# Will this change to a Trainium2 kernel pass its check?

The kernel runs 3 model parts in a row (lintf, moonenc, read2) on the 8 cores of one Trainium2 chip. It is written with Tile and Bass and kept as a source tree under src/, which a build step joins into one file. The check builds it, runs it in the instruction-level simulator with the race detector on, and compares the outputs with a reference. The source before the change passes.

## The change

~~~diff
--- a/src/common/arena.py
+++ b/src/common/arena.py
@@ -20,7 +20,7 @@
     "lintf.mix": (0, 1, 0),
     "lintf.project": (0, 1), "lintf.norm2": (2, 3),
     "lintf.up": (0, 1, 2, 3, 4, 5, 6, 7), "lintf.down": (0, 1, 2, 3),
-    "lintf.finish": (0, 1),
+    "lintf.finish": 0, "lintf.rest": (1, 6),
     "moon.angles": 5, "moon.norm": (7, 5), "moon.k_q": (0, 2), "moon.v": (4, 5), "moon.heads": (3, 6),
     "moon.scores": (0, 1),
     "moon.rows": 4, "moon.by_token": 7, "moon.weights": (5, 6),
--- a/src/lintf/config.py
+++ b/src/lintf/config.py
@@ -6,4 +6,5 @@
 HEADS, HEAD = 2, 64
 OWN = 96
 UP = 512
+FIRST, HALF = 416, 304
 
--- a/src/lintf/finish.py
+++ b/src/lintf/finish.py
@@ -1,31 +1,28 @@
 from src.common.arena import PSUM
 from src.common.core import Alu, counts, touch, whole
 from src.common.products import product, row_of_ones
-from src.lintf.config import OWN
-BANKS = PSUM["lintf.finish"]
-def total(k, t, c):
-    cols = slice(512 * c, 512 * c + 512)
-    parts = [(k.const.ident[:OWN, :OWN], t.part[:, r, cols]) for r in range(8)]
-    return product(k, k.banks[BANKS[c]][:OWN, :], [row_of_ones(k, OWN, k.const.b_mdown[:, cols]), *parts])
-def add(k, t, c):
-    return k.nc.vector.tensor_tensor(t.y0[c][:], k.banks[BANKS[c]][:OWN, :], t.res[:, 512 * c:512 * c + 512], op=Alu.add)
-def run(k, t, c):
+from src.lintf.config import FIRST, HALF, OWN
+BANK = PSUM["lintf.finish"]
+def columns(c, h):
+    if c == 0:
+        return slice(0, FIRST), slice(0, FIRST)
+    return slice(FIRST + HALF * h, FIRST + HALF * h + HALF), slice(HALF * h, HALF * h + HALF)
+def total(k, t, c, h, bank):
+    cols, mine = columns(c, h)
+    parts = [(k.const.ident[:OWN, :OWN], t.part[c][:, r, mine]) for r in range(8)]
+    return product(k, k.banks[bank][:OWN, :mine.stop - mine.start], [row_of_ones(k, OWN, k.const.b_mdown[:, cols]), *parts])
+def add(k, t, c, h, bank):
+    cols, mine = columns(c, h)
+    return k.nc.vector.tensor_tensor(t.y0[c][:, mine], k.banks[bank][:OWN, :mine.stop - mine.start], t.res[:, cols], op=Alu.add)
+def first(k, t):
     done = {}
-    with k.tc.tile_critical(name=f"lintf_finish{c}", done=done):
-        touch(k.nc.vector, t.y0[c])
-        total(k, t, c).then_inc(k.mm, 1)
-        if c == 0:
-            k.nc.tensor.nop().then_inc(k.pace, 1)
+    with k.tc.tile_critical(name="lintf_finish", done=done):
+        touch(k.nc.vector, t.y0[0])
+        total(k, t, 0, 0, BANK).then_inc(k.mm, 1)
+        k.nc.tensor.nop().then_inc(k.pace, 1)
         k.nc.vector.wait_ge(k.mm, 1)
-        add(k, t, c).then_inc(k.mm_d, 1)
+        add(k, t, 0, 0, BANK).then_inc(k.mm_d, 1)
         counts(done, (k.mm, 1))
-        done[(k.mm_d, 1)] = [t.y0[c], t.part, t.res, k.const.ones, k.const.b_mdown, k.const.ident, k.banks[BANKS[c]]]
+        done[(k.mm_d, 1)] = [t.y0[0], t.part[0], t.res, k.const.ones, k.const.b_mdown, k.const.ident, k.banks[BANK]]
         whole(done)
-class Rows:
-    def __init__(self, k, t, x):
-        self.k, self.t, self.x = k, t, x
-    def copy(self):
-        self.k.nc.scalar.copy(self.x[:], self.t.y0[0][:, :416]).then_inc(self.k.e1, 1)
-    def end(self, done):
-        done[(self.k.e1, 1)] = [self.x, self.t.y0[0]]
 
--- a/src/lintf/layer.py
+++ b/src/lintf/layer.py
@@ -2,6 +2,8 @@
 from src.common.core import BF, whole
 from src.lintf import attend, fold, mlp, outproj
 from src.lintf import finish as last
+from src.lintf import rest as other
+from src.lintf.config import FIRST, WIDTH
 def attend_and_share(k, t):
     attend.run(k, t)
     with exchange.open_(k, 1, t.mixA) as cc:
@@ -22,20 +24,27 @@
             exchange.arrived(cc, c, gains[c], t.h2A[c])
         exchange.left(k, cc, 4, 4, *t.h2T)
 def expand_and_share(k, t, idle):
-    with exchange.open_(k, 2, t.part) as cc:
+    with exchange.open_(k, 2, t.part[0]) as cc:
         mlp.run(k, t, idle)
-        gain = 0
-        for i in range(6):
-            gain += exchange.scatter(cc, 0, t.part[16 * i:16 * i + 16], t.yp[i][:], "R (S a) n -> S a R n", sent=1)
-        exchange.arrived(cc, 0, gain, t.part)
-        exchange.left(k, cc, 1, 6, *t.yp)
-def finish(k, t, c):
-    last.run(k, t, c)
-def rows(k, t, x):
-    return last.Rows(k, t, x)
+        send_tiles(k, cc, t.part[0], t.yp)
+def send_tiles(k, cc, part, tiles):
+    gain = 0
+    for i, rows in enumerate(tiles):
+        gain += exchange.scatter(cc, 0, part[16 * i:16 * i + 16], rows[:], "R (S a) n -> S a R n", sent=1)
+    exchange.arrived(cc, 0, gain, part)
+    exchange.left(k, cc, 1, len(tiles), *tiles)
+def finish(k, t):
+    last.first(k, t)
+def rest(k, t, first, x=None):
+    return other.Groups(k, t, first, x)
+def share_rest(k, t):
+    with exchange.open_(k, 2, t.part[1]) as cc:
+        send_tiles(k, cc, t.part[1], t.yq)
+def total(k, t):
+    return other.Total(k, t)
 def keep_rows(k, t):
     rows = k.nc.dram_tensor("y0_mine", [96, 1024], BF)
-    for c in range(2):
-        k.nc.sync.dma_start(out=rows[:, 512 * c:512 * c + 512], in_=t.y0[c][:])
+    for y0, cols in zip(t.y0, (slice(0, FIRST), slice(FIRST, WIDTH))):
+        k.nc.sync.dma_start(out=rows[:, cols], in_=y0[:])
     return rows
 
--- a/src/lintf/mlp.py
+++ b/src/lintf/mlp.py
@@ -2,7 +2,7 @@
 from src.common import warm
 from src.common.core import Act, counts, touch, whole
 from src.common.products import product
-from src.lintf.config import TILES
+from src.lintf.config import FIRST, TILES
 ORDER = (2, 0, 3, 1)
 TURNS = ((2,), (0,), (3, 1))
 def up(k, t, n, turn):
@@ -20,20 +20,17 @@
     src = k.banks[PSUM["lintf.up"][n]][:, :384].rearrange("p (r i a) -> p r i a", r=4, i=TILES)
     dst = t.hidT[:, m, :, 64 * c:64 * c + 64].rearrange("p i (r a) -> p r i a", r=4)
     k.nc.scalar.activation(dst, src, Act.Gelu_apprx_tanh, bias=t.b_up[:, m:m + 1]).then_inc(k.mm_a, 1)
-def down(k, t, n):
-    i, c = n // 2, n % 2
-    if n < 4:
-        k.nc.tensor.wait_ge(k.mm_a, 8)
-    else:
-        k.nc.tensor.wait_ge((k.pv_a, k.pv_d)[c], i - 1)
-    steps = [(t.hidT[:, kk, i, :], t.w_dn[:, kk, 512 * c:512 * c + 512]) for kk in range(4)]
-    product(k, k.banks[PSUM["lintf.down"][n % 4]], steps).then_inc(k.pv, 1)
-def keep(k, t, n):
-    i, c = n // 2, n % 2
-    engine, event = ((k.nc.scalar, k.pv_a), (k.nc.vector, k.pv_d))[c]
-    engine.wait_ge(k.pv, n + 1)
-    copy = engine.tensor_copy if c else engine.copy
-    copy(t.yp[i][:, 512 * c:512 * c + 512], k.banks[PSUM["lintf.down"][n % 4]][:]).then_inc(event, 1)
+def down(k, t, i):
+    k.nc.tensor.wait_ge(k.mm_a, 8)
+    if i >= 4:
+        k.nc.tensor.wait_ge((k.pv_a, k.pv_d)[i % 2], i // 2 - 1)
+    steps = [(t.hidT[:, kk, i, :], t.w_dn[:, kk, :FIRST]) for kk in range(4)]
+    product(k, k.banks[PSUM["lintf.down"][i % 4]][:, :FIRST], steps).then_inc(k.pv, 1)
+def keep(k, t, i):
+    engine, event = ((k.nc.scalar, k.pv_a), (k.nc.vector, k.pv_d))[i % 2]
+    engine.wait_ge(k.pv, i + 1)
+    copy = engine.tensor_copy if i % 2 else engine.copy
+    copy(t.yp[i][:], k.banks[PSUM["lintf.down"][i % 4]][:, :FIRST]).then_inc(event, 1)
 def run(k, t, idle):
     done, b = {}, k.banks
     with k.tc.tile_critical(name="lintf_mlp", done=done):
@@ -47,14 +44,13 @@
                     gelu(k, t, n)
             if turn == 1:
                 k.nc.tensor.nop().then_inc(k.pace, 1)
-        for n in range(2 * TILES):
-            down(k, t, n)
-            keep(k, t, n)
-        counts(done, (k.mm, 8), (k.mm_a, 8), (k.pv, 12))
         for i in range(TILES):
-            done[(k.pv_a, i + 1)] = [t.yp[i]]
-            done[(k.pv_d, i + 1)] = [t.yp[i]]
-        done[(k.pv_a, 6)] += [b[0], b[2]]
-        done[(k.pv_d, 6)] += [*t.h2A, t.w_up, t.b_up, t.hidT, t.w_dn, k.const.ident, *b]
+            down(k, t, i)
+            keep(k, t, i)
+        counts(done, (k.mm, 8), (k.mm_a, 8), (k.pv, 6))
+        for i in range(TILES):
+            done[((k.pv_a, k.pv_d)[i % 2], i // 2 + 1)] = [t.yp[i]]
+        done[(k.pv_a, 3)] += [b[0], b[2]]
+        done[(k.pv_d, 3)] += [*t.h2A, t.w_up, t.b_up, t.hidT, t.w_dn, k.const.ident, *b]
         whole(done)
 
--- a/src/lintf/plan.py
+++ b/src/lintf/plan.py
@@ -19,13 +19,14 @@
         ("w_o", "flip", 0, (128, 8, 1024), BF),
         ("w_up", "flip", 16384, (128, 8, 512), BF),
         ("b_up", "flip", 54272, (128, 4), F32),
-        ("w_dn", "flip", 24576, (128, 4, 1024), BF),
+        ("w_dn", "moon", 54912, (128, 4, 1024), BF),
         *((f"h2A{c}", "flip", 32768 + 3072 * c, (128, 8, 2, 96), BF) for c in range(4)),
-        ("hidT", "flip", 45056, (128, 4, 6, 128), BF),
-        ("part", "flip", 0, (96, 8, 1024), BF),
+        ("hidT", "table", 0, (128, 4, 6, 128), BF),
+        ("part0", "flip", 0, (96, 8, 416), BF), ("part1", "flip", 6656, (96, 8, 608), BF),
         ("sT", "live", 0, (128, 6, 2, 256), BF),
         ("qkT", "live", 6144, (128, 3, 768), BF),
-        *((f"yp{i}", "live", 2048 * i, (128, 1024), BF) for i in range(6)),
+        *((f"yp{i}", "live", 2048 * i, (128, 416), BF) for i in range(6)),
+        *((f"yq{i}", "table", 46080 + 1216 * i, (128, 608), BF) for i in range(6)),
         ("va", "flip", 51200, (128, 6, 2, 65), BF),
         ("mix", "live", 13856, (128, 6, 128), BF),
         ("mixT", "mail", 0, (128, 8, 6, 16), BF),
@@ -33,13 +34,14 @@
         ("res", "live", 13856, (96, 1024), F32),
         *((f"h2T{c}", "mail", 384 * c, (128, 2, 96), BF) for c in range(4)),
         ("h2", "live", 19616, (96, 1024), BF),
-        *((f"y0_{c}", "flip", 16384 + 1024 * c, (96, 512), BF) for c in range(2)),
+        ("y0_0", "flip", 16384, (96, 416), BF), ("y0_1", "flip", 17216, (96, 608), BF),
     ])
     t.x = [getattr(t, f"x{i}") for i in range(6)]
     t.w = [t.w_q, t.w_k, t.w_v]
     t.y0 = [t.y0_0, t.y0_1]
     t.h2A, t.h2T = [t.h2A0, t.h2A1, t.h2A2, t.h2A3], [t.h2T0, t.h2T1, t.h2T2, t.h2T3]
-    t.yp = [getattr(t, f"yp{i}") for i in range(6)]
+    t.yp, t.yq = ([getattr(t, f"{name}{i}") for i in range(6)] for name in ("yp", "yq"))
+    t.part = [t.part0, t.part1]
     return t
 def first_loads(t, ins):
     rows = [(t.g_row, t.g_row[:], ins["lintf_g_a"].rearrange("(o n) -> o n", o=1)), (t.b_row, t.b_row[:], ins["lintf_b_a"].rearrange("(o n) -> o n", o=1))]
--- /dev/null
+++ b/src/lintf/rest.py
@@ -0,0 +1,44 @@
+from src.common.arena import PSUM
+from src.common.core import counts
+from src.common.products import product
+from src.lintf import finish
+from src.lintf.config import FIRST, HALF, TILES
+BANKS = PSUM["lintf.rest"]
+class Groups:
+    def __init__(self, k, t, first, x=None):
+        self.k, self.t, self.first, self.x, self.count = k, t, first, x, TILES
+    def fill(self):
+        k, t = self.k, self.t
+        for m in range(self.count):
+            i, h = divmod(self.first + m, 2)
+            bank, cols = k.banks[BANKS[m % 2]][:, :HALF], slice(FIRST + HALF * h, FIRST + HALF * h + HALF)
+            if m >= 2:
+                k.nc.tensor.wait_ge(k.e3, m - 1)
+            product(k, bank, [(t.hidT[:, kk, i, :], t.w_dn[:, kk, cols]) for kk in range(4)]).then_inc(k.e2, 1)
+            k.nc.scalar.wait_ge(k.e2, m + 1)
+            k.nc.scalar.copy(t.yq[i][:, HALF * h:HALF * h + HALF], bank).then_inc(k.e3, 1)
+    def after(self):
+        if self.x is not None:
+            self.k.nc.scalar.copy(self.x[:], self.t.y0[0][:]).then_inc(self.k.e1, 1)
+    def end(self, done):
+        k, t = self.k, self.t
+        counts(done, (k.e2, self.count))
+        tiles = {(self.first + m) // 2 for m in range(self.count)}
+        done[(k.e3, self.count)] = [t.hidT, t.w_dn, *(t.yq[i] for i in sorted(tiles)), *(k.banks[b] for b in BANKS)]
+        if self.x is not None:
+            done[(k.e1, 1)] = [self.x, t.y0[0]]
+class Total:
+    def __init__(self, k, t):
+        self.k, self.t = k, t
+    def fill(self):
+        for h in range(2):
+            finish.total(self.k, self.t, 1, h, BANKS[h]).then_inc(self.k.e2, 1)
+    def after(self):
+        for h in range(2):
+            self.k.nc.vector.wait_ge(self.k.e2, h + 1)
+            finish.add(self.k, self.t, 1, h, BANKS[h]).then_inc(self.k.e3, 1)
+    def end(self, done):
+        k, t = self.k, self.t
+        counts(done, (k.e2, 2))
+        done[(k.e3, 2)] = [t.y0[1], t.part[1], t.res, k.const.ones, k.const.b_mdown, k.const.ident, *(k.banks[b] for b in BANKS)]
+
--- a/src/moonenc/enter.py
+++ b/src/moonenc/enter.py
@@ -55,7 +55,7 @@
         touch(k.nc.vector, t.h, t.hT, t.turn, t.hd_k, t.out)
         touch(k.nc.scalar, t.hT, t.hd_k, t.out)
         touch(k.nc.gpsimd, k.norm.root)
-        norm.run(k, t, rows[:, :WIDTH], "moonenc_g_a", l, 0, 0, 0, 8 if beside else 12, beside)
+        norm.run(k, t, rows[:, :WIDTH], "moonenc_g_a", l, 0, 0, 0, 12, beside)
         norm.ready(k, 0, 0)
         project(k, t, l, 0)
         project(k, t, l, 1)
--- a/src/moonenc/layer.py
+++ b/src/moonenc/layer.py
@@ -15,8 +15,8 @@
         attend.run(k, t, l, idle)
         gain = exchange.scatter(cc, 0, t.mixA[:], t.mixT[:], "R e S t -> S e R t")
         exchange.arrived(cc, 0, gain, t.mixA)
-def finish(k, t, l, idle):
-    tail.run(k, t, l, idle)
+def finish(k, t, l, idle, beside=None):
+    tail.run(k, t, l, idle, beside)
 def round_rows(k, t):
     k.nc.vector.tensor_copy(t.y1[:], t.x[:])
 
--- a/src/moonenc/mlp.py
+++ b/src/moonenc/mlp.py
@@ -16,9 +16,9 @@
     k.nc.scalar.wait_ge(k.mm, 2 + g)
     k.nc.scalar.activation(t.gT[:, first:last, :].rearrange("p m t -> p (m t)"), k.banks[PSUM["moon.up"][g]][:, :OWN * (last - first)],
                            Act.Gelu_apprx_tanh).then_inc(k.mm_a, 1)
-def run(k, t, l):
+def run(k, t, l, beside):
     nc = k.nc
-    norm.run(k, t, t.x[:], "moonenc_g_m", l, 0, 0, 0, 13)
+    norm.run(k, t, t.x[:], "moonenc_g_m", l, 0, 0, 0, 13, beside)
     norm.ready(k, 0, 0)
     nc.scalar.preload_act_table(Act.Gelu_apprx_tanh)
     for g in range(3):
--- a/src/moonenc/norm.py
+++ b/src/moonenc/norm.py
@@ -8,7 +8,10 @@
     norms.stats(k, 0, x, OWN, EPS)
     norms.shift(k, 0, OWN)
     norms.scale(k, 0, t.h[:], x, OWN, nc.vector)
-    warm.inline(k, PSUM["idle"], idle)
+    if beside:
+        beside.fill()
+    else:
+        warm.inline(k, PSUM["idle"], idle)
     nc.tensor.wait_ge(k.scaled, 1)
     for g in range(2):
         nc.tensor.wait_ge((k.flip_a, k.flip_d)[g], (left_a, left_d)[g])
@@ -20,9 +23,10 @@
             n = 2 * g + j
             put = flips.gain_out(engine, t.hT[:KP, n, :], k.half(BANKS[g])[:KP, j * OWN:(j + 1) * OWN], gains[:KP, n:n + 1])
         put.then_inc((k.flip_a, k.flip_d)[g], 1)
-    warm.inline(k, PSUM["idle"], 2)
     if beside:
-        beside.copy()
+        beside.after()
+    else:
+        warm.inline(k, PSUM["idle"], 2)
 def ready(k, left_a, left_d):
     k.nc.tensor.wait_ge(k.flip_a, left_a + 1)
     k.nc.tensor.wait_ge(k.flip_d, left_d + 1)
--- a/src/moonenc/tail.py
+++ b/src/moonenc/tail.py
@@ -2,7 +2,7 @@
 from src.common.core import counts, touch, whole
 from src.moonenc import mlp, outproj
 from src.moonenc.plan import weight
-def run(k, t, l, idle):
+def run(k, t, l, idle, beside=None):
     done, c, b = {}, k.const, k.banks
     with k.tc.tile_critical(name=f"moon_tail{l}", done=done):
         touch(k.nc.vector, t.x, t.h, t.hT)
@@ -10,12 +10,14 @@
         touch(k.nc.gpsimd, k.norm.root)
         warm.inline(k, 4, idle)
         outproj.run(k, t, l)
-        mlp.run(k, t, l)
+        mlp.run(k, t, l, beside)
         more = norms.finish(k, done, 1)
         counts(done, (k.flip, 2), (k.flip_a, 1), (k.flip_d, 1), (k.mm, 5), (k.mm_a, 3))
         done[(k.mm, 1)] = [weight(t, "w_o", l)]
         done[(k.mm_d, 2)] = [
             t.x, t.h, t.hT, t.mixA, t.gT, *(weight(t, n, l) for n in ("w_up", "w_dn", "b_dn")), c.ident, c.late_f, c.ones, *b, *more,
         ]
+        if beside:
+            beside.end(done)
         whole(done)
 
--- a/src/schedule.py
+++ b/src/schedule.py
@@ -34,29 +34,29 @@
     n = weights.run("load_moon0", n, up0 + dn0 + tables[2:3], pace=1)
     lintf.expand_and_share(k, lt, 10)
     table.run(k, rt, 2)
-    lintf.finish(k, lt, 0)
+    lintf.finish(k, lt)
     n = weights.run("load_table3", n, tables[3:5], pace=2)
-    moonenc.enter_and_share(k, mt, 0, lt.y0[0], lintf.rows(k, lt, mt.x))
+    moonenc.enter_and_share(k, mt, 0, lt.y0[0], lintf.rest(k, lt, 0, mt.x))
     table.run(k, rt, 3)
-    n = weights.run("load_moon1", n, up1 + dn1, pace=3)
+    n = weights.run("load_moon1", n, up1, pace=3)
     moonenc.attend_and_share(k, mt, 0, 4)
-    lintf.finish(k, lt, 1)
+    table.run(k, rt, 4)
+    moonenc.finish(k, mt, 0, 0, lintf.rest(k, lt, 6))
+    lintf.share_rest(k, lt)
+    n = weights.run("load_table5", n, moonenc_plan.qkvo_loads(mt, ins, 1) + dn1 + tables[:2] + tables[5:], pace=4)
+    moonenc.enter_and_share(k, mt, 1, mt.x, lintf.total(k, lt))
     y0 = lintf.keep_rows(k, lt)
-    moonenc.finish(k, mt, 0, 2)
-    n = weights.run("load_table5", n, moonenc_plan.qkvo_loads(mt, ins, 1) + tables[5:] + tables[:2], pace=4)
-    moonenc.enter_and_share(k, mt, 1, mt.x)
-    table.run(k, rt, 4)
+    table.run(k, rt, 0)
     moonenc.attend_and_share(k, mt, 1, 4)
-    table.run(k, rt, 5)
+    table.run(k, rt, 1)
     moonenc.finish(k, mt, 1, 0)
     n = weights.run("load_read", n, read2_plan.mlp_loads(rt, ins), pace=5)
     read2.fold(k, rt)
     read2.enter_and_share(k, rt, mt.x)
     read2.clear(k, rt)
     moonenc.round_rows(k, mt)
-    table.run(k, rt, 0)
     read2.gate_and_share(k, rt)
-    table.run(k, rt, 1)
+    table.run(k, rt, 5)
     read2.sum_and_share(k, rt)
     halves = [(y0[:, 512 * c:512 * c + 512], outs[0][:, 512 * c:512 * c + 512]) for c in range(2)]
     read2.read_and_share(k, rt, halves, (mt.y1[:], outs[1]), 7)
~~~

## Review

The diff gives new bank numbers to lintf.finish and lintf.rest in src/common/arena.py and new offsets in the regions flip, table and moon. This look asks how that file places the regions and the PSUM banks, and which banks the code beside lintf.rest names.

~~~text
$ cat -n src/common/arena.py | sed -n '1,80p'
1	from concourse import mybir
2	BF, F32 = mybir.dt.bfloat16, mybir.dt.float32
3	SIZE = {BF: 2, F32: 4}
4	REGIONS = {
5	    "const": (0, 6400),
6	    "mail": (6400, 3392),
7	    "moon": (9792, 66560),
8	    "table": (76352, 55296),
9	    "flip": (131648, 55296),
10	    "live": (186944, 25888),
11	}
12	TOTAL = 212832
13	BANKS, PAIRED = 8, 4
14	PSUM = {
15	    "lintf.flip": (0, 1),
16	    "lintf.sums": (5, 6, 7, 5),
17	    "lintf.qkv": (2, 3), "lintf.heads": 5,
18	    "lintf.rows": 4,
19	    "lintf.scores": 6, "lintf.state": 7,
20	    "lintf.mix": (0, 1, 0),
21	    "lintf.project": (0, 1), "lintf.norm2": (2, 3),
22	    "lintf.up": (0, 1, 2, 3, 4, 5, 6, 7), "lintf.down": (0, 1, 2, 3),
23	    "lintf.finish": (0, 1),
24	    "moon.angles": 5, "moon.norm": (7, 5), "moon.k_q": (0, 2), "moon.v": (4, 5), "moon.heads": (3, 6),
25	    "moon.scores": (0, 1),
26	    "moon.rows": 4, "moon.by_token": 7, "moon.weights": (5, 6),
27	    "moon.mix": (7, 0, 2),
28	    "moon.project": 0, "moon.up": (1, 2, 3), "moon.down": 4,
29	    "read.enter": 0, "read.gate": 0, "read.roots": (1, 5), "read.hid": 2, "read.down": (3, 4),
30	    "read.logits": (0, 1, 2, 3), "read.flip": (4, 5), "read.out": (6, 7), "read.merge": (0, 4),
31	    "table": (0, 1, 2, 3),
32	    "idle": 6,
33	}
34	class Arena:
35	    def __init__(self, nc):
36	        self.nc, self.base, self.placed = nc, -(-nc.sbuf_base // 32) * 32, {}
37	        self.slab = nc.sbuf_tensor("slab", [128, TOTAL // 4], F32)
38	        self.slab.__enter__()
39	    def close(self):
40	        self.slab.__exit__(None, None, None)
41	    def place(self, name, region, at, shape, dtype):
42	        first, size = REGIONS[region]
43	        need = SIZE[dtype]
44	        for n in shape[1:]:
45	            need *= n
46	        assert at % 32 == 0 and at + need <= size, f"{name}: {at} + {need} bytes in {region} ({size})"
47	        assert name not in self.placed, name
48	        self.placed[name] = self.nc.alloc_sbuf_tensor_at(name, list(shape), dtype, offset=self.base + first + at)
49	        return self.placed[name]
50	    def place_all(self, prefix, rows):
51	        out = type(prefix, (), {})()
52	        for name, region, at, shape, dtype in rows:
53	            setattr(out, name, self.place(f"{prefix}_{name}", region, at, shape, dtype))
54	        return out
~~~

The arena file shows fixed slots and shared PSUM banks: moon.up and moon.scores hold 1, moon.heads holds 6, idle is 6; the diff gives lintf.rest (1, 6). It does not show what orders neighbours in time. The diff calls touch, counts and whole from src/common/core.py; what do they tell Tile about a tile written in a critical section?

~~~text
$ cat -n src/common/core.py | sed -n '1,80p'
1	from concourse import mybir
2	from src.common import arena
3	BF, F32 = mybir.dt.bfloat16, mybir.dt.float32
4	Act, Alu, AX = mybir.ActivationFunctionType, mybir.AluOpType, mybir.AxisListType
5	EVENTS = (
6	    "stat", "rsq", "shift", "scaled",
7	    "flip", "flip_a", "flip_d",
8	    "mm", "mm_a", "mm_d",
9	    "low", "exp", "top",
10	    "val", "val_a",
11	    "score", "score_a", "score_d",
12	    "pv", "pv_d", "pv_a",
13	    "e0", "e1", "e2", "e3",
14	)
15	class Core:
16	    def __init__(self, tc):
17	        self.tc, self.nc = tc, tc.nc
18	        nc = self.nc
19	        self.arena = arena.Arena(nc)
20	        self.pairs = [nc.alloc_psum_tensor(f"pair{b}", [128, 1024], F32) for b in range(arena.PAIRED // 2)]
21	        single = [nc.alloc_psum_tensor(f"bank{b}", [128, 512], F32) for b in range(arena.PAIRED, arena.BANKS)]
22	        self.banks = [pair[:, 512 * h:512 * h + 512] for pair in self.pairs for h in range(2)] + [one[:] for one in single]
23	        for name in EVENTS:
24	            setattr(self, name, tc.alloc_semaphore(name))
25	        self.pace = tc.alloc_semaphore("pace")
26	    def half(self, b):
27	        return self.banks[b].bitcast(BF)
28	    def close(self):
29	        self.arena.close()
30	def counts(done, *pairs):
31	    for event, count in pairs:
32	        done.setdefault((event, count), [])
33	def whole(done):
34	    for event, tensors in done.items():
35	        handles = {str(one.name): one for one in (getattr(t, "tensor", t) for t in tensors)}
36	        done[event] = [one[:] for one in handles.values()]
37	def touch(engine, *tensors):
38	    engine.clobber_nop([engine.lower_ap(getattr(t, "tensor", t)[:]) for t in tensors])
~~~

core.py shows that touch is a clobber_nop on one engine and that done hands back whole handles, banks 0 and 1 being one pair; what Tile makes of it is still open. From banks (1, 6) in the diff and idle 6 in arena.py: which lines in src/ write or read idle, warm or the e1, e2 and e3 semaphores that rest.py uses?

~~~text
$ grep -rnE 'warm\.|def inline|PSUM\["(idle|moon\.(k_q|heads|v|up))"|k\.e[123]\b' src
src/common/warm.py:1:def inline(k, bank, count, blocks=4):
src/moonenc/norm.py:11:    warm.inline(k, PSUM["idle"], idle)
src/moonenc/norm.py:23:    warm.inline(k, PSUM["idle"], 2)
src/moonenc/tail.py:11:        warm.inline(k, 4, idle)
src/moonenc/weigh.py:9:    k.nc.tensor.wait_ge(k.e1, 2)
src/moonenc/weigh.py:19:    k.nc.tensor.wait_ge(k.e1, 1)
src/moonenc/mlp.py:12:        put = product(k, k.banks[PSUM["moon.up"][g]][:, OWN * (m - first):OWN * (m - first + 1)], steps)
src/moonenc/mlp.py:17:    k.nc.scalar.activation(t.gT[:, first:last, :].rearrange("p m t -> p (m t)"), k.banks[PSUM["moon.up"][g]][:, :OWN * (last - first)],
src/moonenc/enter.py:8:BANKS, V_BANKS, FLIP_BANKS = PSUM["moon.k_q"], PSUM["moon.v"], PSUM["moon.heads"]
src/moonenc/scores.py:9:        k.nc.gpsimd.tensor_copy(dst[:HEAD].rearrange("p (r t) -> p r t", r=8), t.got[:HEAD, :, n, :]).then_inc(k.e1, 1)
src/moonenc/scores.py:14:    warm.inline(k, 2 * (i % 2), 1)
src/moonenc/attend.py:12:        warm.inline(k, 4, idle)
src/moonenc/attend.py:25:            warm.inline(k, weigh.UNITS[1], 2)
src/moonenc/attend.py:45:    counts(done, (k.e0, 1), (k.e1, 2), (k.score, 6), (k.score_d, 6), (k.low, 6), (k.flip, 4), (k.flip_d, 6), (k.mm, weigh.COUNT), (k.exp, weigh.COUNT),
src/read2/readout.py:11:    nc.vector.tensor_copy(t.xK[:].rearrange("p k (r a) -> p k r a", r=8), t.hA[:].rearrange("p r k a -> p k r a")).then_inc(k.e3, 1)
src/read2/readout.py:14:        nc.vector.tensor_scalar(t.hf[:, kk, :], t.xK[:, kk, :], gain[:, kk:kk + 1], None, op0=Alu.mult).then_inc(k.e3, 1)
src/read2/readout.py:18:    put.then_inc(k.e3, 1)
src/read2/readout.py:26:            k.nc.tensor.wait_ge(k.e3, 2 + kk)
src/read2/readout.py:29:        k.nc.tensor.wait_ge(k.e3, 6)
src/read2/readout.py:104:        warm.inline(k, FLIP[0], idle)
src/read2/readout.py:151:    counts(done, (k.e3, 6), (k.score, 12), (k.score_d, 12), (k.low, 4), (k.e0, 3), (k.exp, 12), (k.flip, 12), (k.flip_d, 12), (k.pv, 12))
src/read2/merge.py:18:    softmax.weights(k, t.wt[:], t.stA[:, :, 0], 1.0, t.tiny[:, 0:1]).then_inc(k.e1, 1)
src/read2/merge.py:19:    nc.vector.wait_ge(k.e1, 1)
src/read2/merge.py:26:    nc.vector.tensor_scalar(t.all[:], t.wt[:], t.tiny[:, 2:3], None, op0=Alu.mult).then_inc(k.e3, 1)
src/read2/merge.py:28:    nc.scalar.wait_ge(k.e3, 1)
src/read2/merge.py:30:        flips.gain_out(nc.vector, t.diag[:, r, :], k.const.ident[:], t.all[:, r:r + 1]).then_inc(k.e2, 1)
src/read2/merge.py:37:        warm.inline(k, 2, idle)
src/read2/merge.py:40:            nc.tensor.wait_ge((k.e2, k.mm_a)[r % 2], r // 2 + 1)
src/read2/merge.py:48:        counts(done, (k.e0, 1), (k.e1, 1), (k.e2, 4), (k.e3, 1), (k.mm, 1))
src/read2/enter.py:13:        nc.scalar.copy(t.x2[:, WIDTH:], x[:OWN, 96:160]).then_inc(k.e1, 1)
src/read2/enter.py:15:        nc.tensor.wait_ge(k.e1, 1)
src/read2/enter.py:19:        counts(done, (k.e0, 1), (k.e1, 1), (k.flip, 1))
src/lintf/layer.py:13:        warm.inline(k, 3, idle)
src/lintf/mlp.py:42:        warm.inline(k, PSUM["lintf.up"][7], idle)
src/lintf/fold.py:19:    put.then_inc(k.e1, 1)
src/lintf/fold.py:21:    k.nc.vector.wait_ge(k.e1, 1)
src/lintf/fold.py:22:    k.nc.vector.tensor_copy(t.g_cols[:], k.banks[GAIN][:, :KT]).then_inc(k.e2, 1)
src/lintf/fold.py:25:    k.nc.scalar.wait_ge(k.e1, 2)
src/lintf/fold.py:31:        k.nc.vector.tensor_tensor(t.w_g[:, :, j, :], t.w[j][:], gain, op=Alu.mult).then_inc(k.e2, 1)
src/lintf/fold.py:33:    k.nc.scalar.wait_ge(k.e2, 1)
(60 lines in all)
~~~

The grep shows e1, e2 and e3 in several files, cut at 40 of 60 lines, and idle warm products in src/moonenc/norm.py, 11 and 23. Hazards named: banks 1 and 6 reused by moon.up, moon.heads or warm before rest.py's readers end, and y0_1 or yq written untouched. What follows norm.run in src/moonenc/enter.py on bank 6, and what does its critical section touch?

~~~text
$ cat -n src/moonenc/enter.py | sed -n '1,80p'
1	from src.common.arena import PSUM
2	from src.common import flips, norms
3	from src.common.core import Alu, counts, touch, whole
4	from src.common.products import product
5	from src.moonenc import norm
6	from src.moonenc.config import HEAD, HEADS, KP, KT, OWN, TURN, WIDTH
7	from src.moonenc.plan import weight
8	BANKS, V_BANKS, FLIP_BANKS = PSUM["moon.k_q"], PSUM["moon.v"], PSUM["moon.heads"]
9	def project(k, t, l, n):
10	    w = weight(t, ("w_k", "w_q")[n], l)
11	    steps = [(t.hT[:KP, kk, :], w[:, kk, :]) for kk in range(KT)]
12	    product(k, k.banks[BANKS[n]][:OWN, :WIDTH], steps).then_inc(k.mm, 1)
13	def values(k, t, l, g):
14	    w = weight(t, "w_v", l)
15	    for j in range(4):
16	        at = HEAD * (4 * g + j)
17	        steps = [(w[:, kk, at:at + HEAD], t.hT[:KP, kk, :]) for kk in range(KT)]
18	        put = product(k, k.banks[V_BANKS[g]][:HEAD, OWN * j:OWN * j + OWN], steps)
19	    put.then_inc(k.val, 1)
20	def keep_values(k, t, g):
21	    k.nc.scalar.wait_ge(k.val, g + 1)
22	    src = k.banks[V_BANKS[g]][:HEAD, :4 * OWN].rearrange("p (h t) -> p h t", h=4)
23	    k.nc.scalar.copy(t.out[:, 4 * g:4 * g + 4, 2, :], src).then_inc(k.val_a, 1)
24	def turn(k, t, n):
25	    nc, z = k.nc, k.banks[BANKS[n]][:OWN, :WIDTH].rearrange("p (h e) -> p h e", h=HEADS)[:, :, :TURN]
26	    hd, shape = (t.hd_k, t.hd_q)[n], [OWN, HEADS, TURN]
27	    by = [t.turn[:, 2 * n + j].rearrange("p h d e -> p h (d e)") for j in range(2)]
28	    nc.vector.wait_ge(k.mm, 1 + n)
29	    for j in range(2):
30	        table = t.tab[:, j:j + 1].rearrange("p o d e -> p o (d e)").to_broadcast(shape)
31	        put = nc.vector.tensor_tensor(by[j], z, table, op=Alu.mult)
32	    put.then_inc(k.low, 1)
33	    nc.vector.drain()
34	    cos, sin = t.turn[:, 2 * n], t.turn[:, 2 * n + 1]
35	    out = hd[:, :, :TURN].rearrange("p h (d e) -> p h d e", e=2)
36	    nc.vector.tensor_tensor(out[:, :, :, 0], cos[:, :, :, 0], sin[:, :, :, 1], op=Alu.subtract)
37	    nc.vector.tensor_tensor(out[:, :, :, 1], cos[:, :, :, 1], sin[:, :, :, 0], op=Alu.add).then_inc(k.top, 1)
38	def rest(k, t, n):
39	    z = k.banks[BANKS[n]][:OWN, :WIDTH].rearrange("p (h e) -> p h e", h=HEADS)
40	    k.nc.scalar.wait_ge(k.low, n + 1)
41	    k.nc.scalar.copy((t.hd_k, t.hd_q)[n][:, :, TURN:], z[:, :, TURN:]).then_inc(k.exp, 1)
42	def flip(k, t, n):
43	    hd = (t.hd_k, t.hd_q)[n]
44	    k.nc.tensor.wait_ge(k.top, n + 1)
45	    k.nc.tensor.wait_ge(k.exp, n + 1)
46	    flips.flip(k, FLIP_BANKS[n], [hd[:, h, :] for h in range(HEADS)], OWN).then_inc(k.flip, 1)
47	def keep(k, t, n):
48	    engine, event = ((k.nc.scalar, k.flip_a), (k.nc.vector, k.flip_d))[n]
49	    engine.wait_ge(k.flip, 3 + n)
50	    src = k.half(FLIP_BANKS[n])[:HEAD, :HEADS * OWN].rearrange("p (h t) -> p h t", h=HEADS)
51	    flips.copy_out(engine, t.out[:, :, n, :], src).then_inc(event, 1)
52	def run(k, t, l, rows, beside=None):
53	    done, c, b = {}, k.const, k.banks
54	    with k.tc.tile_critical(name=f"moon_enter{l}", done=done):
55	        touch(k.nc.vector, t.h, t.hT, t.turn, t.hd_k, t.out)
56	        touch(k.nc.scalar, t.hT, t.hd_k, t.out)
57	        touch(k.nc.gpsimd, k.norm.root)
58	        norm.run(k, t, rows[:, :WIDTH], "moonenc_g_a", l, 0, 0, 0, 8 if beside else 12, beside)
59	        norm.ready(k, 0, 0)
60	        project(k, t, l, 0)
61	        project(k, t, l, 1)
62	        values(k, t, l, 0)
63	        turn(k, t, 0)
64	        rest(k, t, 0)
65	        flip(k, t, 0)
66	        values(k, t, l, 1)
67	        turn(k, t, 1)
68	        keep_values(k, t, 0)
69	        keep(k, t, 0)
70	        rest(k, t, 1)
71	        flip(k, t, 1)
72	        keep_values(k, t, 1)
73	        keep(k, t, 1)
74	        more = norms.finish(k, done, 1)
75	        counts(done, (k.flip, 4), (k.flip_a, 2), (k.mm, 2), (k.low, 2), (k.top, 2), (k.exp, 2), (k.val, 2))
76	        done[(k.val_a, 2)] = [t.out, b[3], b[5], b[7]]
77	        done[(k.flip_d, 2)] = [
78	            t.out, rows, t.h, t.hd_k, t.hd_q, t.hT, t.tab, t.turn, weight(t, "w_k", l), weight(t, "w_q", l), weight(t, "w_v", l), c.ident, c.late_f, *b, *more,
79	        ]
80	        if beside:
~~~

enter.py closes one side: flip n=1 into bank 6 waits top and exp at 2 (lines 44 to 45), and turn and rest issue after norm.run on the vector and scalar engines. Lines 55 to 57 touch neither y0_1 nor yq. The diff moves w_dn to moon 54912 and has src/moonenc/plan.py give its neighbours: which tiles lie there, and which loads fill them?

~~~text
$ cat -n src/moonenc/plan.py | sed -n '1,80p'
1	from src.common.core import BF, F32
2	from src.moonenc.config import KP
3	def place(k):
4	    rows = [(f"w_{n}{l}", "moon", 3328 * j, (KP, 4, 416), BF) for j, n in enumerate("qkv") for l in range(2)]
5	    rows += [(f"w_o{l}", "moon", 9984, (52, 8, 416), BF) for l in range(2)]
6	    for l in range(2):
7	        at = 16640 + 24960 * l
8	        rows += [
9	            (f"w_up{l}", "moon", at, (KP + 1, 4, 1664), BF),
10	            (f"w_dn{l}", "moon", at + 13312, (128, 13, 416), BF),
11	            (f"b_dn{l}", "moon", at + 24128, (1, 416), BF),
12	        ]
13	    return k.arena.place_all("moon", rows + [
14	        ("pT", "live", 0, (128, 4608), BF),
15	        ("turn", "live", 0, (96, 4, 8, 16, 2), F32),
16	        ("out", "live", 4096, (52, 8, 3, 96), BF),
17	        ("vB", "live", 4608, (52, 768), BF),
18	        ("gT", "live", 0, (128, 13, 96), BF),
19	        ("got", "live", 17952, (128, 8, 3, 96), BF),
20	        ("kB", "flip", 51200, (128, 768), BF),
21	        ("qB", "flip", 52736, (128, 768), BF),
22	        ("V", "flip", 54304, (128, 6, 53), BF),
23	        ("mix", "live", 9216, (128, 6, 52), BF),
24	        ("mixT", "live", 9856, (52, 8, 96), BF),
25	        ("hd_k", "live", 9216, (96, 8, 52), BF),
26	        ("hd_q", "live", 10048, (96, 8, 52), BF),
27	        ("mixA", "live", 11392, (52, 8, 96), BF),
28	        ("h", "live", 12928, (96, 416), BF),
29	        ("hT", "live", 24896, (128, 4, 96), BF),
30	        ("x", "live", 22848, (96, 416), F32),
31	        ("nm", "live", 24512, (128, 6), BF),
32	        ("inv", "live", 24544, (128, 6), F32),
33	        ("tab", "live", 24576, (96, 2, 16, 2), F32),
34	        ("raw", "live", 22848, (128, 6, 2, 16), BF),
35	        ("y1", "live", 12928, (96, 416), BF),
36	    ])
37	def weight(t, name, l):
38	    return getattr(t, f"{name}{l}")
39	def qkvo_loads(t, ins, l):
40	    out = []
41	    for n in "kqv":
42	        w = weight(t, f"w_{n}", l)
43	        out.append((w, w[:], ins[f"moonenc_w_{n}"][l].rearrange("(p k) n -> p k n", p=KP)))
44	    w = weight(t, "w_o", l)
45	    return out + [(w, w[:], ins["moonenc_w_o"][l].rearrange("(h e) n -> e h n", h=8))]
46	def mlp_loads(t, ins, l):
47	    up, dn, bd = (weight(t, n, l) for n in ("w_up", "w_dn", "b_dn"))
48	    return [
49	        (up, up[:KP], ins["moonenc_w_up"][l].rearrange("(p k) n -> p k n", p=KP)),
50	        (up, up[KP:, 3, :], ins["moonenc_b_up"][l].rearrange("(o n) -> o n", o=1)),
51	    ], [
52	        (dn, dn[:], ins["moonenc_w_down"][l].rearrange("(k p) n -> p k n", p=128)),
53	        (bd, bd[:], ins["moonenc_b_down"][l].rearrange("(o n) -> o n", o=1)),
54	    ]
55	def angle_loads(t, ins):
56	    return [(t.raw, t.raw[:, :, j, :], ins[n].rearrange("(i p) n -> p i n", p=128)) for j, n in enumerate(("moonenc_cos", "moonenc_sin"))]
~~~

moonenc/plan.py puts w_dn1 at 41600 + 13312 = 54912 in moon, over the new lintf w_dn, and shows no moon tile over res (live 13856 to 17952); dn1 must follow rest.py's last product. The table, flip and const neighbours of hidT, yq, part1, y0_1 and b_mdown are not shown: which other lines in src/ place tiles there?

~~~text
$ grep -rnE '\("?f?"?[a-zA-Z0-9_{}]+"?, "(table|const|mail)"|"table"|rt\.|tables|b_mdown|"flip", [0-9a-z*+ ]+, \((1|9|12)[0-9]*, (3|4|8|1[0-9]*|52)[^0-9]' src
src/schedule.py:19:    tables = read2_plan.table_loads(rt, ins)
src/schedule.py:32:    moonenc.tables(k, mt)
src/schedule.py:34:    n = weights.run("load_moon0", n, up0 + dn0 + tables[2:3], pace=1)
src/schedule.py:38:    n = weights.run("load_table3", n, tables[3:5], pace=2)
src/schedule.py:46:    n = weights.run("load_table5", n, moonenc_plan.qkvo_loads(mt, ins, 1) + tables[5:] + tables[:2], pace=4)
src/common/arena.py:8:    "table": (76352, 55296),
src/common/arena.py:31:    "table": (0, 1, 2, 3),
src/common/constants.py:15:        ("ident", "const", 0, (128, 128), BF),
src/common/constants.py:16:        ("mask", "const", 256, (128, 256), BF),
src/common/constants.py:17:        ("ones", "const", 1472, (128, 128), BF),
src/common/constants.py:18:        ("raw", "const", 768, (ROWS, 128), BF),
src/common/constants.py:19:        ("cols", "const", 1024, (128, ROWS), F32),
src/common/constants.py:20:        ("late", "const", 1152, (128, WIDE), BF),
src/common/constants.py:21:        ("late_f", "const", 1312, (128, WIDE), F32),
src/common/constants.py:22:        ("b_o", "const", 1728, (1, 1024), BF),
src/common/constants.py:23:        ("b_mdown", "const", 3776, (1, 1024), BF),
src/common/constants.py:61:    return loads + [bias_row(ins, t, row) for row in ("b_o", "b_mdown")]
src/common/norms.py:4:        ("st", "const", 5824, (128, 6, 2, 6), F32),
src/common/norms.py:5:        ("mv", "const", 6112, (128, 6, 2), F32),
src/common/norms.py:6:        ("root", "const", 6176, (128, 6), F32),
src/common/norms.py:7:        ("shift", "const", 6208, (128, 6), F32),
src/common/norms.py:8:        ("power", "const", 6240, (128, 1), F32),
src/moonenc/layer.py:4:def tables(k, t):
src/moonenc/layer.py:5:    prepare.tables(k, t)
src/moonenc/prepare.py:6:def tables(k, t):
src/moonenc/prepare.py:8:    with k.tc.tile_critical(name="moon_tables", done=done):
src/read2/plan.py:5:        *((f"tab{q}", "table", 9216 * q, (128, 8, 576), BF) for q in range(PAIRS)),
src/read2/plan.py:6:        *((f"wide{q}", "flip", 9216 * q, (128, 4, 1024), BF) for q in range(PAIRS)),
src/read2/plan.py:11:        ("o", "mail", 0, (128, 576), BF),
src/read2/plan.py:12:        ("st", "mail", 1152, (128, 2), F32),
src/read2/plan.py:20:        ("xT", "mail", 1664, (128, 5, 16), BF),
src/read2/plan.py:21:        ("xA", "mail", 1856, (128, 8, 5, 16), BF),
src/read2/plan.py:24:        ("yT", "mail", 0, (128, 8, 5, 16), BF),
src/read2/plan.py:27:        ("zT", "mail", 1664, (128, 5, 16), BF),
src/read2/plan.py:28:        ("hA", "mail", 1856, (128, 8, 5, 16), BF),
src/read2/plan.py:41:        ("res", "mail", 0, (128, 576), BF),
src/read2/table.py:25:    done, b, base = {}, k.banks, PSUM["table"][0]
src/lintf/plan.py:4:        *((f"x{i}", "table", 2048 * i, (128, 1024), BF) for i in range(6)),
src/lintf/plan.py:5:        ("xT", "table", 12288, (128, 8, 768), BF),
src/lintf/plan.py:6:        *((f"w_{n}", "table", 24576 + 2048 * j, (128, 8, 128), BF) for j, n in enumerate("qkv")),
(64 lines in all)
~~~

The grep, cut at 40 of 64 lines, shows const tiles clear of b_mdown, tab{q} at table 9216*q, over hidT (q 0) and yq (q 5), and wide{q} at flip 9216*q, over part1 and y0 for q 0 and 1. New hazard: tables[:2] load before rest.py's Total. What does table_loads write, tab or wide, and who else lies there?

~~~text
$ cat -n src/read2/plan.py | sed -n '1,75p'
1	from src.common.core import BF, F32
2	from src.read2.config import GROUP, GROUPS, PAIRS
3	def place(k):
4	    t = k.arena.place_all("read", [
5	        *((f"tab{q}", "table", 9216 * q, (128, 8, 576), BF) for q in range(PAIRS)),
6	        *((f"wide{q}", "flip", 9216 * q, (128, 4, 1024), BF) for q in range(PAIRS)),
7	        *((f"last{q}", "flip", 9216 * q + 8192, (128, 512), BF) for q in range(PAIRS)),
8	        ("P", "moon", 0, (128, 3, 512), BF),
9	        ("PT", "moon", 3072, (128, 3, 4, 128), BF),
10	        ("acc", "moon", 6144, (128, 576), F32),
11	        ("o", "mail", 0, (128, 576), BF),
12	        ("st", "mail", 1152, (128, 2), F32),
13	        ("diag", "moon", 9600, (128, 8, 128), BF),
14	        ("w_gu", "moon", 16640, (128, 5, 2, 192), BF),
15	        ("w_dn", "moon", 20480, (96, 2, 640), BF),
16	        ("x2", "moon", 23040, (16, 640), BF),
17	        ("sg", "moon", 24320, (128, 192), F32),
18	        ("hid", "moon", 25088, (128, 192), BF),
19	        ("hidT", "moon", 25472, (96, 2, 128), BF),
20	        ("xT", "mail", 1664, (128, 5, 16), BF),
21	        ("xA", "mail", 1856, (128, 8, 5, 16), BF),
22	        ("xK", "moon", 27424, (128, 5, 128), BF),
23	        ("sq", "moon", 28704, (128, 5, 128), BF),
24	        ("yT", "mail", 0, (128, 8, 5, 16), BF),
25	        ("yA", "moon", 31264, (128, 8, 5, 16), BF),
26	        ("z", "moon", 32544, (128, 5, 16), F32),
27	        ("zT", "mail", 1664, (128, 5, 16), BF),
28	        ("hA", "mail", 1856, (128, 8, 5, 16), BF),
29	        ("hf", "moon", 34304, (128, 6, 128), BF),
30	        ("mx", "moon", 35840, (128, GROUPS), F32),
31	        ("sums", "moon", 35904, (128, GROUPS), F32),
32	        ("neg", "moon", 35968, (128, 4), F32),
33	        ("alpha", "moon", 36000, (128, 4), F32),
34	        ("wt", "moon", 36128, (128, 8), F32),
35	        ("all", "moon", 36160, (128, 8), F32),
36	        ("tiny", "moon", 36192, (128, 4), F32),
37	        ("ms", "moon", 36224, (128, 1), F32),
38	        ("rstd", "moon", 36256, (128, 1), F32),
39	        *((f"oA{g}", "moon", 41600 + 2304 * g, (128, 2, 576), BF) for g in range(4)),
40	        ("stA", "moon", 50816, (128, 8, 2), F32),
41	        ("res", "mail", 0, (128, 576), BF),
42	    ])
43	    t.oA = [getattr(t, f"oA{g}") for g in range(4)]
44	    for name in ("tab", "wide", "last"):
45	        setattr(t, name, [getattr(t, f"{name}{q}") for q in range(PAIRS)])
46	    return t
47	def mlp_loads(t, ins):
48	    out = []
49	    for j, n in enumerate(("w_gate", "w_up")):
50	        src = ins["read2_" + n]
51	        out.append((t.w_gu, t.w_gu[:, :4, j, :], src[:512].rearrange("(k p) n -> p k n", p=128)))
52	        out.append((t.w_gu, t.w_gu[:64, 4, j, :], src[512:]))
53	    src = ins["read2_w_down"].rearrange("(k p) n -> p k n", p=96)
54	    return out + [(t.w_dn, t.w_dn[:, :, :576], src), (t.w_dn, t.w_dn[:, :, 576:], src[:, :, 512:])]
55	def table_loads(t, ins):
56	    rows = 2 * GROUP
57	    return [(t.tab[q], t.tab[q][:], ins["read2_table"][rows * q:rows * q + rows].rearrange("(p b) n -> p b n", p=128)) for q in range(PAIRS)]
~~~

The diff orders table.run(k, rt, q) anew, and the grep shows src/read2/table.py, 25 taking the table banks 0 to 3, with lintf.rest holding bank 1. Which tiles does that critical section read and write, on which engines, and does anything in it advance pace or clear the banks that a rest.py copy may still read?

~~~text
$ cat -n src/read2/table.py | sed -n '1,50p'
1	from src.common.arena import PSUM
2	from src.common.core import counts, whole
3	def flip(k, t, q, b, base):
4	    if b >= 4:
5	        k.nc.tensor.wait_ge((k.flip_a, k.flip_d)[b % 2], b // 2 - 1)
6	    bank = k.half(base + b % 4)
7	    for kk in range(4):
8	        put = k.nc.tensor.transpose(bank[:, 128 * kk:128 * kk + 128], t.tab[q][:, b, 128 * kk:128 * kk + 128], k.const.ident[:])
9	    put.then_inc(k.flip, 1)
10	def keep(k, t, q, b, base):
11	    engine, event = ((k.nc.scalar, k.flip_a), (k.nc.vector, k.flip_d))[b % 2]
12	    engine.wait_ge(k.flip, b + 1)
13	    src = k.half(base + b % 4)[:, :512].rearrange("p (k v) -> p k v", k=4)
14	    (engine.tensor_copy if b % 2 else engine.copy)(t.wide[q][:, :, 128 * b:128 * b + 128], src).then_inc(event, 1)
15	def last(k, t, q, base):
16	    nc, bank = k.nc, k.half(base)
17	    nc.tensor.wait_ge(k.flip_a, 3)
18	    for b in range(4):
19	        for g in range(2):
20	            put = nc.tensor.transpose(bank[64 * g:64 * g + 64, 128 * b:128 * b + 128], t.tab[q][:, 4 * g + b, 512:], k.const.ident[:])
21	    put.then_inc(k.flip, 1)
22	    nc.scalar.wait_ge(k.flip, 9)
23	    nc.scalar.copy(t.last[q][:], bank[:, :512]).then_inc(k.flip_a, 1)
24	def run(k, t, q):
25	    done, b, base = {}, k.banks, PSUM["table"][0]
26	    with k.tc.tile_critical(name=f"table{q}", done=done):
27	        for n in range(8):
28	            flip(k, t, q, n, base)
29	            keep(k, t, q, n, base)
30	        last(k, t, q, base)
31	        counts(done, (k.flip, 9))
32	        done[(k.flip_a, 5)] = [t.tab[q], k.const.ident, t.wide[q], t.last[q], *b[base:base + 4]]
33	        done[(k.flip_d, 4)] = [t.wide[q], b[base + 1], b[base + 3]]
34	        whole(done)
~~~

read2/plan.py, 57 shows table_loads writing tab{q}, tab0 over hidT and tab5 over yq, both loaded after share_rest in the diff; table.py, 14 and 23 write wide and last, run 0 and 1 after keep_rows. The diff keeps pace=4 and moves dn1 there. Which lines advance or wait on pace, and how do src/ lines define weights.run and the exchange calls?

~~~text
$ grep -rnE '\bpace\b|def (run|open_|scatter|arrived|left)\(|exchange\.open_|ring\[|SLOTS|alloc_semaphore' src
src/schedule.py:10:def run(tc, ins, outs):
src/schedule.py:34:    n = weights.run("load_moon0", n, up0 + dn0 + tables[2:3], pace=1)
src/schedule.py:38:    n = weights.run("load_table3", n, tables[3:5], pace=2)
src/schedule.py:41:    n = weights.run("load_moon1", n, up1 + dn1, pace=3)
src/schedule.py:46:    n = weights.run("load_table5", n, moonenc_plan.qkvo_loads(mt, ins, 1) + tables[5:] + tables[:2], pace=4)
src/schedule.py:52:    n = weights.run("load_read", n, read2_plan.mlp_loads(rt, ins), pace=5)
src/common/core.py:24:            setattr(self, name, tc.alloc_semaphore(name))
src/common/core.py:25:        self.pace = tc.alloc_semaphore("pace")
src/common/stream.py:6:        self.ring = [k.tc.alloc_semaphore(f"load{r}") for r in range(RING)]
src/common/stream.py:7:    def run(self, name, first, loads, pace=0, queues=(0,)):
src/common/stream.py:10:            if pace:
src/common/stream.py:11:                k.nc.sync.wait_ge(k.pace, pace)
src/common/stream.py:16:                    queue.wait_ge(self.ring[slot], 16 * turn)
src/common/stream.py:17:                queue.dma_start(out=dst, in_=src).then_inc(self.ring[slot], 16)
src/common/stream.py:18:                done[(self.ring[slot], 16 * turn + 16)] = [tensor]
src/common/exchange.py:5:def open_(k, sems, *buffers):
src/common/exchange.py:9:def scatter(cc, n, into, source, pattern, sent=None):
src/common/exchange.py:28:def arrived(cc, n, gain, *buffers):
src/common/exchange.py:30:def left(k, cc, n, sends, *sources):
src/moonenc/norm.py:5:def run(k, t, x, gain, l, flipped, left_a, left_d, idle, beside=None):
src/moonenc/tail.py:5:def run(k, t, l, idle):
src/moonenc/layer.py:9:    with exchange.open_(k, 1, t.got) as cc:
src/moonenc/layer.py:14:    with exchange.open_(k, 1, t.mixA) as cc:
src/moonenc/mlp.py:19:def run(k, t, l):
src/moonenc/enter.py:52:def run(k, t, l, rows, beside=None):
src/moonenc/outproj.py:6:def run(k, t, l):
src/moonenc/outproj.py:9:    nc.tensor.nop().then_inc(k.pace, 1)
src/moonenc/attend.py:4:def run(k, t, l, idle):
src/moonenc/attend.py:27:                k.nc.tensor.nop().then_inc(k.pace, 1)
src/read2/layer.py:9:    with exchange.open_(k, 1, t.xA) as cc:
src/read2/layer.py:14:    with exchange.open_(k, 1, t.yA) as cc:
src/read2/layer.py:19:    with exchange.open_(k, 1, t.hA) as cc:
src/read2/layer.py:25:    with exchange.open_(k, 5 + len(t.oA), t.stA, *t.oA, slot, room) as cc:
src/read2/readout.py:98:def run(k, t, idle):
src/read2/roots.py:7:def run(k, t, bank):
src/read2/merge.py:32:def run(k, t, idle):
src/read2/gate.py:52:def run(k, t):
src/read2/enter.py:5:def run(k, t, x):
src/read2/table.py:24:def run(k, t, q):
src/read2/gather.py:2:def run(k, t):
(49 lines in all)
~~~

The pace nops stand in lintf mlp and finish (diff), src/moonenc/attend.py, 27 and src/moonenc/outproj.py, 9, which leaves load_table5 behind the layer 0 outproj; stream.py, 11 waits on sync. share_rest opens a second exchange with send_tiles. In src/common/exchange.py, which queue carries its sends, what keeps a peer from writing part1 early, and what does left promise for yq?

~~~text
$ cat -n src/common/exchange.py | sed -n '1,45p'
1	from concourse import mybir
2	from concourse.replica_groups import get_cc_xor_peer_info
3	CORES = [list(range(8))]
4	BITS = mybir.dt.uint16
5	def open_(k, sems, *buffers):
6	    return k.tc.collective(replica_groups=CORES, shared_outs=[b[:] for b in buffers], sems=sems)
7	def gather(cc, n, into, source, pattern, sent=None):
8	    return cc.remote_dma_broadcast_einops(into, source, remote_sem=cc.sems[n], repeat=pattern, local_sem=cc.sems[sent] if sent else None)
9	def scatter(cc, n, into, source, pattern, sent=None):
10	    return cc.remote_dma_broadcast_einops(into, source, remote_sem=cc.sems[n], rearrange=pattern, local_sem=cc.sems[sent] if sent else None)
11	def to_first(k, cc, *sends):
12	    peers = {}
13	    for arm in k.tc.SwitchCoreId([mybir.EngineType.Pool]):
14	        rank = arm.logical % 8
15	        for r in range(8):
16	            peers[r] = get_cc_xor_peer_info(arm.logical - rank + r, r, node_id_4=arm.node_id_4)
17	        mine = peers[rank]
18	        for sems, buffers, source in sends:
19	            group = 8 // len(buffers)
20	            cc.remote_dma(buffers[rank // group][:, rank % group].bitcast(BITS), source[:].bitcast(BITS), remote_sem=cc.sems[sems[rank // group]],
21	                          pid=mine.peer_pid, routing_id=mine.peer_routing_id, dma_engine_mask=mine.peer_dma_mask)
22	        if rank == 0:
23	            for sems, buffers, _ in sends:
24	                group = 8 // len(buffers)
25	                for g, (n, buffer) in enumerate(zip(sems, buffers)):
26	                    gain = sum(peers[r].peer_dma_mask.bit_count() for r in range(group * g, group * g + group))
27	                    cc.wait_inc(cc.sems[n], gain, acquire=[buffer[:]])
28	def arrived(cc, n, gain, *buffers):
29	    cc.wait_inc(cc.sems[n], gain, acquire=[b[:] for b in buffers])
30	def left(k, cc, n, sends, *sources):
31	    cc.wait_inc(cc.sems[n], sends * k.nc.gpsimd.remote_dma_broadcast_local_sem_inc, acquire_for_writing=[s[:] for s in sources],
32	                block_collective=True)
33	def release(cc, n, *buffers):
34	    return cc.remote_sem_update_broadcast(cc.sems[n], release=[b[:] for b in buffers]).ins.remote_sem_inc()
35	def credited(cc, n, gain):
36	    cc.wait_inc(cc.sems[n], gain, block_collective=True)
37	def rows_in_pieces(k, cc, first, slot, pieces, other, room):
38	    views = [view(slot, source) for source, _ in pieces]
39	    arrived(cc, first, gather(cc, first, views[0], pieces[0][0], "R p n -> S R p n"), slot)
40	    beside = view(room, other[0])
41	    arrived(cc, first + 1, gather(cc, first + 1, beside, other[0], "R p n -> S R p n"), room)
42	    store_rows(k, views[0], pieces[0][1])
43	    credit = release(cc, first + 2, slot)
44	    store_rows(k, beside, other[1])
45	    credited(cc, first + 2, credit)
~~~

exchange.py shows shared_outs on open, arrived as the acquire of part1 and left as acquire_for_writing of yq, and line 13 names Pool for to_first; the queue of scatter was not shown. Still open from the diff: what lay at moon 54912, table 0 and table 46080 before w_dn, hidT and yq. Which lintf lines place tiles there, load w_dn or touch hidT?

~~~text
$ grep -rnE '"(moon|table|flip)"|w_dn|touch\(|WIDTH =|WIDTH,' src/lintf
src/lintf/config.py:3:TOKENS, WIDTH, HIDDEN = 768, 1024, 4096
src/lintf/mlp.py:29:    steps = [(t.hidT[:, kk, i, :], t.w_dn[:, kk, 512 * c:512 * c + 512]) for kk in range(4)]
src/lintf/mlp.py:40:        touch(k.nc.scalar, t.hidT, *t.yp)
src/lintf/mlp.py:41:        touch(k.nc.vector, *t.yp)
src/lintf/mlp.py:58:        done[(k.pv_d, 6)] += [*t.h2A, t.w_up, t.b_up, t.hidT, t.w_dn, k.const.ident, *b]
src/lintf/plan.py:4:        *((f"x{i}", "table", 2048 * i, (128, 1024), BF) for i in range(6)),
src/lintf/plan.py:5:        ("xT", "table", 12288, (128, 8, 768), BF),
src/lintf/plan.py:6:        *((f"w_{n}", "table", 24576 + 2048 * j, (128, 8, 128), BF) for j, n in enumerate("qkv")),
src/lintf/plan.py:7:        ("high", "table", 30720, (6, 384), BF),
src/lintf/plan.py:8:        ("pairs", "table", 31488, (6, 384), BF),
src/lintf/plan.py:9:        ("rows", "table", 32256, (6, 6, 128), BF),
src/lintf/plan.py:10:        ("six", "table", 33792, (128, 6, 6), BF),
src/lintf/plan.py:11:        ("b6", "table", 33888, (128, 8, 6), BF),
src/lintf/plan.py:12:        ("sel", "table", 34016, (128, 12), BF), ("low", "table", 34048, (6, 1), F32), ("one", "table", 34080, (128, 1), F32),
src/lintf/plan.py:13:        ("e", "table", 39936, (128, 3, 256), F32),
src/lintf/plan.py:14:        ("w_g", "table", 43008, (128, 8, 3, 128), BF),
src/lintf/plan.py:15:        ("qk", "table", 33792 + 320, (128, 3, 384), BF),
src/lintf/plan.py:16:        ("g_row", "table", 36864, (1, 1024), BF), ("b_row", "table", 50688, (1, 1024), BF), ("b_qkv", "table", 52736, (1, 384), BF),
src/lintf/plan.py:17:        ("state", "table", 53504, (128, 2, 65), BF),
src/lintf/plan.py:19:        ("w_o", "flip", 0, (128, 8, 1024), BF),
src/lintf/plan.py:20:        ("w_up", "flip", 16384, (128, 8, 512), BF),
src/lintf/plan.py:21:        ("b_up", "flip", 54272, (128, 4), F32),
src/lintf/plan.py:22:        ("w_dn", "flip", 24576, (128, 4, 1024), BF),
src/lintf/plan.py:23:        *((f"h2A{c}", "flip", 32768 + 3072 * c, (128, 8, 2, 96), BF) for c in range(4)),
src/lintf/plan.py:24:        ("hidT", "flip", 45056, (128, 4, 6, 128), BF),
src/lintf/plan.py:25:        ("part", "flip", 0, (96, 8, 1024), BF),
src/lintf/plan.py:29:        ("va", "flip", 51200, (128, 6, 2, 65), BF),
src/lintf/plan.py:36:        *((f"y0_{c}", "flip", 16384 + 1024 * c, (96, 512), BF) for c in range(2)),
src/lintf/plan.py:53:    for w, n, order, parts in ((t.w_o, "w_o", "(k p)", 4), (t.w_up, "w_mup", "(p k)", 2), (t.w_dn, "w_mdown", "(k p)", 2)):
src/lintf/outproj.py:46:        touch(k.nc.scalar, t.h2, t.res, *t.h2T[:2])
src/lintf/outproj.py:47:        touch(k.nc.vector, t.h2, *t.h2T[2:])
src/lintf/outproj.py:48:        touch(k.nc.gpsimd, k.norm.root)
src/lintf/finish.py:15:        touch(k.nc.vector, t.y0[c])
~~~

The lintf lines show no tile in moon, so none under the new w_dn at 54912; x0 to x2 lie under the new hidT, w_g, b_row and b_qkv under yq. mlp.py, 40 touches hidT; yq and y0_1 have no touch in the diff. Does Tile order an untouched first write inside tile_critical against earlier owners of the bytes, according to docs?

~~~text
$ grep -rnE 'tile_critical|clobber_nop|critical section|overlap.*(tensor|tile|depend)' docs
(library or docs, not printed)
~~~

02-tile.md, 154 says of sections with done= that Tile orders accesses to tensors that alloc_sbuf_tensor_at made share bytes, if their names differ and no handle is self-built, outside bodies and where a body begins or ends; line 118 says that Tile puts in no waits between one instruction of a body and another. Its exact rule for untouched writes with done was not read. This run asks whether the kernel passes, with that rule, mlp.py's norm.ready and unread norm lines still open.

## Verdict

1. The change splits lintf's down product at column 416, runs the other 608 columns beside two moon norms on banks 1 and 6, moves hidT and w_dn, splits part in two, resizes the two y0 tiles from 512 columns each to 416 and 608, and adds yq.
2. SBUF: w_dn lies over w_dn1 (41600 + 13312 = 54912), hidT over tab0, yq over tab5. The diff puts dn1 and those tables behind share_rest, at pace 4, after the layer 0 outproj nop. part1 and y0 lie under wide0, last0, wide1 and last1, written by table.run 0 and 1 after keep_rows. No moon tile covers res at live 13856 to 17952.
3. Banks: product m reuses the bank of m - 2 and waits e3 at m - 1, so that copy is done. Idle products on bank 6 are skipped when beside is set. In enter.py, flip 1 on bank 6 waits top and exp at 2, issued after rest.py's vector adds or scalar copies. moon.up on bank 1 likely waits through norm.ready for flip_a, issued after the copies.
4. Semaphores: e1 to e3 have no other user in enter.py; rest.py's end lists e2 and e3.
5. Queues: share_rest precedes load_table5, and tail 0 needs none of its loads, so no cycle was found.
6. Weightiest and open: untouched first writes of yq and y0_1, whose earlier owners are long dead. The rule of 02-tile.md, 154, with its conditions as given above, likely covers them. It comes out as passes.

Forecast: passes.

## The check

~~~text
tile_stack_lintf_moonenc_read2.py: 48 modules, 2018 lines
Relative error of output 0 in the simulator: 2.978e-03
Relative error of output 1 in the simulator: 3.474e-03
Relative error of output 2 in the simulator: 1.018e-02
1 passed
~~~

## What the pass rests on

The run passed, with relative errors of 2.978e-03, 3.474e-03 and 1.018e-02, so no named hazard fired; the output does not show why. In the diff's rest.py, Groups uses banks 1 and 6 three times each per section, so it reuses each twice. This run asks what the check reports when the tensor engine no longer waits on e3 there.

In src/lintf/rest.py, Groups.fill puts product m in the bank of product m - 2, and the tensor engine's wait on e3 at m - 1 holds it until the scalar engine has copied that bank to yq. The scalar engine waits on e2 for the product, but nothing else in the loop makes the tensor engine wait for the copy. Without the wait, product 2 can write bank 1 (pair0) while copy 0 still reads it, so the race detector should stop the run with RaceCondition.

~~~diff
--- a/src/lintf/rest.py
+++ b/src/lintf/rest.py
@@ -12,8 +12,6 @@
         for m in range(self.count):
             i, h = divmod(self.first + m, 2)
             bank, cols = k.banks[BANKS[m % 2]][:, :HALF], slice(FIRST + HALF * h, FIRST + HALF * h + HALF)
-            if m >= 2:
-                k.nc.tensor.wait_ge(k.e3, m - 1)
             product(k, bank, [(t.hidT[:, kk, i, :], t.w_dn[:, kk, cols]) for kk in range(4)]).then_inc(k.e2, 1)
             k.nc.scalar.wait_ge(k.e2, m + 1)
             k.nc.scalar.copy(t.yq[i][:, HALF * h:HALF * h + HALF], bank).then_inc(k.e3, 1)
~~~

The build succeeds and the run likely stops with RaceCondition in the layer 0 enter section, between a tensor engine matmul of Groups.fill and a scalar copy to yq, on pair0 or bank6.

~~~text
tile_stack_lintf_moonenc_read2.py: 48 modules, 2016 lines
E   concourse.bass_interp.WorkerRaceCondition: Worker process crashed during simulation: 1 (exit code 1), 2 (exit code 1), 3 (exit code 1), 4 (exit code 1), 5 (exit code 1), 6 (exit code 1), 7 (exit code 1), 8 (exit code 1)
E   Worker 1 raised bass_rust.PsumBankConflict: PSUM bank conflict (core 0): PE WRITE(pair0) and the earlier Activation READ(pair0) both use PSUM bank 1, partitions 0-31, and nothing orders them: the earlier instruction is Activation instruction #79 and engine PE is only synchronized with Activation instructions through #78. Two engines may not access one 2048-byte PSUM bank within the same 32-partition quadrant at the same time, reads included and whether or not their bytes overlap (here partitions 0-127 on Activation and 0-127 on PE): the bank is one single-ported RAM per partition and the hardware does not arbitrate. On trn2 the NEFF runs to completion and NRT reports TRAINIUM_NC_ERROR_TYPE_PSUM_COLLISION (NRT_EXEC_COMPLETED_WITH_ERR, code 1004), a colliding read can return corrupted data and a colliding Activation or DVE write is mostly dropped; measured for every pairing of a PE write, an Activation read or write and a DVE read or write in one block, clean across quadrants and across banks. Order the two with a semaphore wait, or put them on different banks. (neuron-cc's schedul
E   Prior Instruction I-1461 : ACT TensorCopy wait:S[flip_a]>=16 out=[dt.bfloat16@timed_kernel/lintf_yq0_154_set:[[608, 128], [1, 304]]] in=[dt.float32@pair0_set+512:[[1024, 128], [1, 304]]]  update:S[e3]++1 layer=timed_kernel
E   Current Instruction I-1468 :  PE Matmult out=[dt.float32@pair0_set+512:[[1024, 128], [1, 304]]] in=[dt.bfloat16@timed_kernel/lintf_w_dn_138_set+416:[[4096, 128], [1, 304]], dt.bfloat16@timed_kernel/lintf_hidT_143_set+128:[[3072, 128], [1, 128]]] start_tensor_calc=True stop_tensor_calc=False tile_size=(128, 128) tile_position=(0, 0)  layer=timed_kernel
E   Prior READ AP: PhysicalAccessPattern(ap=[[1024, 128], [1, 304]], offset=512, dtype=dt.float32, dynamic_ap_info=None, memref='pair0', memsetref='pair0_set', shape_register=None, bass_ap=None)
E   Current WRITE AP: PhysicalAccessPattern(ap=[[1024, 128], [1, 304]], offset=512, dtype=dt.float32, dynamic_ap_info=None, memref='pair0', memsetref='pair0_set', shape_register=None, bass_ap=None)
E   Prior Instruction Traceback:
E     File "test_sim_stack_lintf_moonenc_read2.py", line 1161, in test_tile_stack_lintf_moonenc_read2
E       _rtest()
E     File "test_sim_stack_lintf_moonenc_read2.py", line 867, in test_tile_stack_lintf_moonenc_read2
E       _ret = tile_stack_lintf_moonenc_read2_kernel(tc, ins, outs)
E     File "src/main.py:13, in tile_stack_lintf_moonenc_read2_kernel
E       schedule__run(tc, ins, outs)
E     File "src/schedule.py:15, in schedule__run
E       schedule__program(k, lt, mt, rt, ins, outs)
E     File "src/schedule.py:39, in schedule__program
E       moonenc_layer__enter_and_share(k, mt, 0, lt.y0[0], lintf_layer__rest(k, lt, 0, mt.x))
E     File "src/moonenc/layer.py:10, in moonenc_layer__enter_and_share
E       moonenc_enter__run(k, t, l, rows, beside)
E     File "src/moonenc/enter.py:58, in moonenc_enter__run
E       moonenc_norm__run(k, t, rows[:, :moonenc_config__WIDTH], "moonenc_g_a", l, 0, 0, 0, 12, beside)
E     File "src/moonenc/norm.py:12, in moonenc_norm__run
E       beside.fill()
E     File "src/lintf/rest.py:17, in fill
E       k.nc.scalar.copy(t.yq[i][:, lintf_config__HALF * h:lintf_config__HALF * h + lintf_config__HALF], bank).then_inc(k.e3, 1)
E   Current Instruction Traceback:
E     File "test_sim_stack_lintf_moonenc_read2.py", line 1161, in test_tile_stack_lintf_moonenc_read2
E       _rtest()
E     File "test_sim_stack_lintf_moonenc_read2.py", line 867, in test_tile_stack_lintf_moonenc_read2
E       _ret = tile_stack_lintf_moonenc_read2_kernel(tc, ins, outs)
E     File "src/main.py:13, in tile_stack_lintf_moonenc_read2_kernel
E       schedule__run(tc, ins, outs)
E     File "src/schedule.py:15, in schedule__run
E       schedule__program(k, lt, mt, rt, ins, outs)
E     File "src/schedule.py:39, in schedule__program
E       moonenc_layer__enter_and_share(k, mt, 0, lt.y0[0], lintf_layer__rest(k, lt, 0, mt.x))
E     File "src/moonenc/layer.py:10, in moonenc_layer__enter_and_share
E       moonenc_enter__run(k, t, l, rows, beside)
E     File "src/moonenc/enter.py:58, in moonenc_enter__run
E       moonenc_norm__run(k, t, rows[:, :moonenc_config__WIDTH], "moonenc_g_a", l, 0, 0, 0, 12, beside)
...
E       common_products__product(k, bank, [(t.hidT[:, kk, i, :], t.w_dn[:, kk, cols]) for kk in range(4)]).then_inc(k.e2, 1)
E     File "src/common/products.py:3, in common_products__product
E       put = k.nc.tensor.matmul(out, lhsT, rhs, start=first and n == 0, stop=last and n == len(steps) - 1)
E   (The other workers' errors are in this exception's `raised`, and on stderr.)
1 failed
~~~

## Why

In src/lintf/rest.py, Groups.fill puts product m, from m = 2 on, in the bank of product m - 2. The tensor engine first waits for e3 at m - 1, a count that the scalar engine's copy of product m - 2 into yq completes. With this wait the changed kernel passed. With it removed, worker 1 raised PsumBankConflict: product 2 wrote bank 1 (pair0) with nothing ordering it after copy 0 into yq0. The runs do not isolate the moves of w_dn and hidT, the untouched first writes of yq and y0_1, or the later dn1 load.

In these runs, bank reuse held where the tensor engine first waited for the earlier readout, as in src/lintf/mlp.py's down before and after the change, and failed where rest.py's wait was removed.

Read before the verdict: src/common/arena.py:1-80, src/common/core.py:1-80, src/moonenc/enter.py:1-80, src/moonenc/plan.py:1-80, src/read2/plan.py:1-75, src/read2/table.py:1-50, src/common/exchange.py:1-45.
